# Will this change to a Trainium2 kernel pass its check?

The kernel runs 3 model parts in a row (electra, cnx2, lstm) on the 8 cores of one Trainium2 chip. It is written with Tile and Bass and kept as a source tree under src/, which a build step joins into one file. The check builds it, runs it in the instruction-level simulator with the race detector on, and compares the outputs with a reference. The source before the change passes.

## The change

~~~diff
--- a/src/cnx2/config.py
+++ b/src/cnx2/config.py
@@ -5,5 +5,6 @@
 MAIN, HALO, TAPS = 48, 3, 7
 WINDOW = MAIN + 2 * HALO
 EPS = 1e-6
+HALVES = (slice(0, 3), slice(3, 6))
 WIDTHS = (WINDOW, MAIN)
 
--- a/src/cnx2/conv.py
+++ b/src/cnx2/conv.py
@@ -1,17 +1,24 @@
-from src.common.kit import F32, P
+from src.common.kit import BF, F32, P
 from src.common.norms import row_norm
 from src.common.turns import turn
-from src.cnx2.config import DIM, EPS, KD, MAIN, TAPS
-from src.common.kit import BF
-def run(kit, work, psum, ex, b):
-    nc = kit.nc
-    taken, diag, out = kit.tile(f"taken{b}"), kit.tile(f"diag{b}"), kit.tile(f"h_out{b}")
-    ps = psum.tile([P, 1024], F32, name="conv_ps", tag="two")
-    for a in range(KD):
-        for j in range(TAPS):
-            nc.tensor.matmul(ps[0:MAIN, a * P : (a + 1) * P], lhsT=taken[a][:, j : j + MAIN], rhs=diag[:, a, j, :], start=j == 0, stop=j == TAPS - 1)
+from src.cnx2.config import DIM, EPS, HALVES, KD, MAIN, TAPS
+class Conv:
+    def __init__(self, kit, psum, b):
+        self.kit, self.b = kit, b
+        self.ps = psum.tile([P, 1024], F32, name="conv_ps", tag="two")
+    def run(self, half):
+        taken, diag = self.kit.tile(f"taken{self.b}"), self.kit.tile(f"diag{self.b}")
+        for a in range(half.start, half.stop):
+            for j in range(TAPS):
+                out = self.ps[0:MAIN, a * P : (a + 1) * P]
+                self.kit.nc.tensor.matmul(out, lhsT=taken[a][:, j : j + MAIN], rhs=diag[:, a, j, :], start=j == 0, stop=j == TAPS - 1)
+def send(kit, work, psum, ex, b, conv):
+    nc, out = kit.nc, kit.tile(f"h_out{b}")
     h = work.tile([MAIN, DIM], BF, name="c_h")
-    row_norm(kit, work, h[:], ps[0:MAIN, 0:DIM], kit.tile(f"c_g_a{b}")[:], kit.tile(f"c_b_a{b}")[:], EPS, DIM // 2)
-    nc.vector.tensor_copy(out[:], turn(kit, psum, h[:], KD))
-    ex.gather((kit.h_in[:], out[:], "R p a t -> S p R a t"))
+    row_norm(kit, work, h[:], conv.ps[0:MAIN, 0:DIM], kit.tile(f"c_g_a{b}")[:], kit.tile(f"c_b_a{b}")[:], EPS, DIM // 2)
+    for i, half in enumerate(HALVES):
+        ps = turn(kit, psum, h[:, half.start * P : half.stop * P], KD // 2)
+        copy = nc.scalar.copy if i else nc.vector.tensor_copy
+        copy(out[:, half, :], ps)
+        ex.gather((kit.h_in[:, :, half, :], out[:, half, :], "R p a t -> S p R a t"))
 
--- a/src/cnx2/down.py
+++ b/src/cnx2/down.py
@@ -1,6 +1,6 @@
 from src.common.kit import ALU, F32, P
 from src.cnx2 import grn
-from src.cnx2.config import HALO, KD, KH, MAIN, ROWS, WIDTHS, WINDOW
+from src.cnx2.config import HALO, HALVES, KD, KH, MAIN, ROWS, WIDTHS, WINDOW
 def product(kit, psum, b, hid, a, tag):
     ps = psum.tile([P, 512], F32, name=f"c_down_{tag}", tag=tag)
     for k in range(KH):
@@ -12,7 +12,7 @@
     out = kit.tile(f"y_out{b}")
     kit.nc.gpsimd.memset(out[:, 0, :, 0:HALO], 0.0)
     kit.nc.gpsimd.memset(out[:, 7, :, WINDOW - HALO :], 0.0)
-def partial(kit, work, psum, ex, b):
+def partial(kit, work, psum, ex, b, meanwhile=None):
     nc, plain, out = kit.nc, kit.plain, kit.tile(f"y_out{b}")
     lo = (WIDTHS[b] - MAIN) // 2
     size = grn.sizes(kit, work, b)
@@ -22,28 +22,33 @@
         nc.scalar.copy(plain[:, a, :], product(kit, psum, b, kit.tile(f"hid{b}"), a, "one"))
         if a == 1:
             grn.send(kit, psum, ex, b, size)
-    for a in range(KD):
-        ps = product(kit, psum, b, kit.tile(f"scaled{b}"), a, "one")
-        if a == 0:
-            inverse = grn.inverse(kit, work, psum, b)
-        by_core = lambda x: x.rearrange("p (s t) -> p s t", t=MAIN)
-        nc.vector.scalar_tensor_tensor(out[:, :, a, lo : lo + MAIN], by_core(ps), inverse[:], by_core(plain[:, a, :]), ALU.mult, ALU.add)
-    if lo:
-        nc.scalar.copy(out[:, 1:8, :, 0:lo], out[:, 0:7, :, MAIN : MAIN + lo])
-        nc.vector.tensor_copy(out[:, 0:7, :, lo + MAIN :], out[:, 1:8, :, lo : 2 * lo])
-    ex.scatter((landing(kit, b), out[:], "R p S a t -> S p R a t"))
+            if meanwhile:
+                meanwhile()
+    by_core = lambda x: x.rearrange("p (s t) -> p s t", t=MAIN)
+    for half in HALVES:
+        for a in range(half.start, half.stop):
+            ps = product(kit, psum, b, kit.tile(f"scaled{b}"), a, "one")
+            if a == 0:
+                inverse = grn.inverse(kit, work, psum, b)
+            nc.vector.scalar_tensor_tensor(out[:, :, a, lo : lo + MAIN], by_core(ps), inverse[:], by_core(plain[:, a, :]), ALU.mult, ALU.add)
+        if lo:
+            nc.scalar.copy(out[:, 1:8, half, 0:lo], out[:, 0:7, half, MAIN : MAIN + lo])
+            nc.vector.tensor_copy(out[:, 0:7, half, lo + MAIN :], out[:, 1:8, half, lo : 2 * lo])
+        ex.scatter((landing(kit, b)[:, :, half, :], out[:, :, half, :], "R p S a t -> S p R a t"))
 def reduce(kit, psum, b):
     nc, width = kit.nc, WIDTHS[b]
-    parts, xb, low = landing(kit, b), kit.tile(f"xb{b}"), kit.tile(f"u{b + 1}")
-    ps = psum.tile([P, 512], F32, name="sum_ps", tag="small")
-    total = ps[:, 0 : KD * width].rearrange("p (a t) -> p a t", a=KD)
-    for r in range(8):
-        nc.tensor.matmul(total, lhsT=kit.ident[:], rhs=parts[:, r, :, :], start=r == 0, stop=r == 7)
+    parts, xb, low, totals = landing(kit, b), kit.tile(f"xb{b}"), kit.tile(f"u{b + 1}"), []
     kit.t[f"taken{b + 1}"] = [low[:, a, :] for a in range(KD)]
+    for half in HALVES:
+        ps = psum.tile([P, 512], F32, name="sum_ps", tag="sum")
+        total = ps[:, 0 : KD // 2 * width].rearrange("p (a t) -> p a t", t=width)
+        for r in range(8):
+            nc.tensor.matmul(total, lhsT=kit.ident[:], rhs=parts[:, r, half, :], start=r == 0, stop=r == 7)
+        totals += [total[:, i, :] for i in range(KD // 2)]
+        for a in range(half.start, half.stop):
+            nc.vector.scalar_tensor_tensor(low[:, a, :], totals[a], kit.c_col(f"ls{b}", a), xb[:, a, :], ALU.mult, ALU.add)
+        yield half, totals
+def keep_full(kit, b, totals):
     for a in range(KD):
-        nc.vector.scalar_tensor_tensor(low[:, a, :], total[:, a, :], kit.c_col(f"ls{b}", a), xb[:, a, :], ALU.mult, ALU.add)
-    return total
-def keep_full(kit, b, total):
-    for a in range(KD):
-        kit.nc.vector.scalar_tensor_tensor(kit.x1_full[:, a, :], total[:, a, :], kit.c_col(f"ls{b}", a), kit.tile(f"xb{b}")[:, a, :], ALU.mult, ALU.add)
+        kit.nc.vector.scalar_tensor_tensor(kit.x1_full[:, a, :], totals[a], kit.c_col(f"ls{b}", a), kit.tile(f"xb{b}")[:, a, :], ALU.mult, ALU.add)
 
--- a/src/cnx2/out.py
+++ b/src/cnx2/out.py
@@ -1,12 +1,14 @@
 from src.common.kit import BF, P
-from src.cnx2.config import DIM, KD, MAIN
-def run(kit, psum, ex):
+from src.cnx2.config import DIM, HALVES, KD, MAIN
+def turned(kit, ex, half):
+    ex.gather((kit.y1T_in[:, :, half, :], kit.u2[:, half, :], "R p a t -> S p R a t"))
+def rows(kit, psum, ex):
     nc = kit.nc
-    ex.gather((kit.y1T_in[:], kit.u2[:], "R p a t -> S p R a t"))
     ps = psum.tile([P, 1024], BF, name="turn_ps", tag="one")
     for a in range(KD):
         nc.tensor.transpose(ps[0:MAIN, a * P : (a + 1) * P], kit.u2[:, a, :], kit.ident[:])
     nc.vector.tensor_copy(kit.y1[:], ps[0:MAIN, 0:DIM])
     ex.gather((kit.y1_d, kit.y1[:], "R p d -> S (R p) d"))
-    nc.sync.dma_start(out=kit.outs[1], in_=kit.y1_d)
+def store(kit):
+    kit.store(kit.outs[1], kit.y1_d)
 
--- a/src/cnx2/up.py
+++ b/src/cnx2/up.py
@@ -1,13 +1,14 @@
 from src.common.kit import ACT, ALU, BF, F32, P
-from src.cnx2.config import KD, KH, MAIN, ROWS
+from src.cnx2.config import HALVES, KD, KH, MAIN, ROWS
 def run(kit, work, psum, b):
     nc, w, hid, squares = kit.nc, kit.tile(f"c_w_up{b}"), kit.tile(f"hid{b}"), kit.tile(f"squares{b}")
-    for m in range(KH):
-        ps = psum.tile([P, 512], F32, name="c_up_ps", tag="one")
-        for k in range(KD):
-            nc.tensor.matmul(
-                ps[:, 0:ROWS].rearrange("p (r t) -> p r t", t=MAIN), lhsT=w[:, k, m * P : (m + 1) * P], rhs=kit.h_in[:, :, k, :], start=k == 0, stop=k == KD - 1
-            )
+    banks = [psum.tile([P, 512], F32, name="c_up_ps", tag="one") for _ in range(KH)]
+    for half in HALVES:
+        for m, ps in enumerate(banks):
+            out = ps[:, 0:ROWS].rearrange("p (r t) -> p r t", t=MAIN)
+            for k in range(half.start, half.stop):
+                nc.tensor.matmul(out, lhsT=w[:, k, m * P : (m + 1) * P], rhs=kit.h_in[:, :, k, :], start=k == 0, stop=k == KD - 1)
+    for m, ps in enumerate(banks):
         nc.scalar.activation(hid[:, m, :], ps[:, 0:ROWS], ACT.Gelu_apprx_tanh, bias=kit.c_col(f"b_up{b}", m), scale=1.0)
         dump = work.tile([P, ROWS], BF, name="squared")
         nc.vector.scalar_tensor_tensor(dump[:], hid[:, m, :], 1.0, hid[:, m, :], ALU.mult, ALU.mult, accum_out=squares[:, m : m + 1])
--- a/src/common/kit.py
+++ b/src/common/kit.py
@@ -5,6 +5,7 @@
 AX = mybir.AxisListType
 CORES = 8
 P = 128
+STORE = 1024
 class Kit:
     def __init__(self, tc, ins, outs):
         whole = lambda x: x[(slice(None),) * len(x.shape)]
@@ -21,6 +22,8 @@
         if self._pid is None:
             self._pid = self.nc.sync.partition_id()
         return self._pid
+    def store(self, out, src):
+        self.nc.sync.dma_start(out=out, in_=src, max_dma_last_dim=STORE)
     def tile(self, name):
         return self.t[name] if name in self.t else self.sb[name]
 def rows(start, count):
--- a/src/electra/out.py
+++ b/src/electra/out.py
@@ -3,5 +3,5 @@
     y0 = kit.y0
     ex.gather((kit.y0_d[FIRST:, :], y0[HALO : HALO + MAIN, :], "R p d -> S (R p) d"), (kit.y0_d[0:FIRST, :], y0[WINDOW:OWN, :], "R p d -> S (R p) d"))
 def store(kit):
-    kit.nc.sync.dma_start(out=kit.outs[0], in_=kit.y0_d)
+    kit.store(kit.outs[0], kit.y0_d)
 
--- a/src/lstm/gates.py
+++ b/src/lstm/gates.py
@@ -7,7 +7,7 @@
     nc, x = kit.nc, kit.y1T_in
     for t in range(GROUPS):
         out = tiles[g][:, t * FILL * BATCH : (t + 1) * FILL * BATCH]
-        for k in range(K):
+        for k in sorted(range(K), key=lambda k: k % 6 // 3):
             nc.tensor.matmul(
                 out.rearrange("p (r w) -> p r w", r=2), lhsT=gate_columns(kit.w_in[:, k, :], g, t), rhs=x[:, 2 * q : 2 * q + 2, k % 6, :],
                 start=t == 0 and k == 0, stop=False, skip_group_check=True,
--- a/src/lstm/leave.py
+++ b/src/lstm/leave.py
@@ -15,5 +15,5 @@
     nc.vector.tensor_tensor(y2[:], v[:], kit.l_norm[:, 2, :], ALU.add)
     ex.gather((landing(kit, q), y2[:], "R (g i) c -> S (R i) (g c)", dict(i=PIECE)))
 def store(kit, q):
-    kit.nc.sync.dma_start(out=kit.outs[2][q * CHUNK * BATCH : (q + 1) * CHUNK * BATCH, :], in_=landing(kit, q))
+    kit.store(kit.outs[2][q * CHUNK * BATCH : (q + 1) * CHUNK * BATCH, :], landing(kit, q))
 
--- a/src/schedule.py
+++ b/src/schedule.py
@@ -6,8 +6,9 @@
 from src.common.psum import Banks
 from src.common.stream import Stream
 from src.electra import attention, ffn, load as electra_load, mix, out as electra_out, plan as electra_plan, qkv
-from src.cnx2 import conv, down, enter, load as cnx2_load, out as cnx2_out, plan as cnx2_plan, taps, up
-from src.cnx2.config import BLOCKS, HALO, KD, MAIN, WINDOW
+from src.cnx2 import down, enter, load as cnx2_load, out as cnx2_out, plan as cnx2_plan, taps, up
+from src.cnx2.config import BLOCKS, HALO, HALVES, KD, MAIN, WINDOW
+from src.cnx2.conv import Conv, send
 from src.lstm import load as lstm_load, plan as lstm_plan, start, tables
 from src.electra.config import HEAD, OWN
 from src.lstm.config import BATCH, CHUNK, CHUNKS, DIM, TRAIL
@@ -15,7 +16,7 @@
 ENGINES = {getattr(mybir.EngineType, x) for x in ("PE", "Activation", "DVE", "Pool", "SP")}
 def run(tc, ins, outs):
     kit = Kit(tc, ins, outs)
-    ex = Exchange(kit, 34)
+    ex = Exchange(kit, 40)
     with tc.tile_pool(name="arena", bufs=1) as pool, tc.tile_pool(name="work", bufs=2) as work, tc.tile_pool(name="banks", bufs=1, space=bass.MemoryType.PSUM) as banks:
         kit.sb = Arena(pool, consts.buffers() + electra_plan.buffers() + cnx2_plan.buffers() + lstm_plan.buffers())
         psum = Banks(banks)
@@ -56,38 +57,47 @@
     taps.build(kit, 0, range(3, 6))
     ffn.down(kit, work, psum)
     stream.run(cnx2_load.rest(kit))
-    electra_out.send(kit, ex)
 def second_layer(kit, ex, work, psum, stream):
     nc = kit.nc
-    psum.use(one=[0, 1, 2, 3], two=[4], small=[6])
+    psum.use(one=[0, 1, 2], sum=[3, 6], two=[4], small=[6])
     enter.run(kit, psum)
-    enter.residual(kit, 0, kit.taken0, 0, WINDOW, masked=True)
+    conv = Conv(kit, psum, 0)
+    for half in HALVES:
+        conv.run(half)
     for b in range(BLOCKS):
-        conv.run(kit, work, psum, ex, b)
+        send(kit, work, psum, ex, b, conv)
         if b == 0:
+            enter.residual(kit, 0, kit.taken0, 0, WINDOW, masked=True)
             taps.build(kit, 1, range(2))
             taps.build(kit, 1, range(2, 3), nc.scalar)
         else:
             tables.build(kit, work, psum)
             tables.norm_vectors(kit, psum)
-            down.keep_full(kit, 0, total)
+            down.keep_full(kit, 0, totals)
             enter.residual(kit, 1, [kit.x1_full[:, a, :] for a in range(KD)], HALO, MAIN)
             start.run(kit, psum)
         warm.spin(kit, psum, 6)
         up.run(kit, work, psum, b)
-        down.partial(kit, work, psum, ex, b)
         if b == 0:
+            stream.hold(kit.hid0[0:1, 0, 0:16])
+            stream.run(lstm_load.feed_forward(kit))
+        down.partial(kit, work, psum, ex, b, meanwhile=None if b else lambda: electra_out.send(kit, ex))
+        if b == 0:
+            electra_out.store(kit)
             taps.build(kit, 1, range(3, 5))
             taps.build(kit, 1, range(5, 6), nc.scalar)
+            conv = Conv(kit, psum, 1)
         warm.spin(kit, psum, 7)
-        total = down.reduce(kit, psum, b)
-        if b == 0:
-            electra_out.store(kit)
-            stream.run(lstm_load.feed_forward(kit))
-    cnx2_out.run(kit, psum, ex)
+        for half, totals in down.reduce(kit, psum, b):
+            if b == 0:
+                conv.run(half)
+            else:
+                cnx2_out.turned(kit, ex, half)
+    cnx2_out.rows(kit, psum, ex)
 def third_layer(kit, ex, work, psum, stream):
     psum.use(gates_a=[0, 1], gates_b=[2, 3], one=[4, 5, 6])
     for q in range(CHUNKS):
         stream.run(lstm_load.residual(kit, q))
+    cnx2_out.store(kit)
     Pipeline(kit, work, psum, ex).run()
 
~~~

## Review

The diff gives up.run KH tiles of tag "one" before any reader, keeps Conv.ps open across other code, and adds tag "sum" on banks 3 and 6. Question: which lines of src/ take PSUM tiles or set the banks of a tag, and with which tags?

~~~text
$ grep -rnE 'psum\.tile\(|psum\.use\(|turn\(kit|class Banks|^KH|^KD|KH,|KH =|Exchange\(' src
src/electra/mix.py:8:    ps = psum.tile([P, 512], F32, name="o_ps", tag="one")
src/electra/config.py:3:KD = DIM // 128
src/electra/config.py:4:KH = HID // 128
src/electra/plan.py:3:from src.electra.config import DIM, HEAD, HID, KD, KH, OWN, ROWS, SPREAD, TILES
src/electra/plan.py:20:        Buffer("e_w_down", [P, KH, DIM], BF, "start", "ffn"),
src/electra/plan.py:30:        Buffer("e_hid", [P, KH, OWN], BF, "ffn", "ffn"),
src/electra/attention.py:11:        ps = self.ps[i] = self.psum.tile([P, 1024], F32, name="score_ps", tag="two")
src/electra/attention.py:25:        self.turned[i] = turn(kit, self.psum, p[:, 0 : SPLIT * P], SPLIT, tag="low"), turn(kit, self.psum, p[:, SPLIT * P :], TILES - SPLIT, tag="high")
src/electra/attention.py:35:        mix = self.psum.tile([P, 1024], F32, name="mix_ps", tag="mix")
src/electra/ffn.py:4:from src.electra.config import DIM, EPS, KD, KH, OWN
src/electra/ffn.py:7:    nc.vector.tensor_copy(kit.x1T[:], turn(kit, psum, kit.x1[:], KD))
src/electra/ffn.py:9:        ps = psum.tile([P, 512], F32, name="up_ps", tag="one")
src/electra/ffn.py:15:    ps = psum.tile([P, 512], F32, name="down_ps", tag="one")
src/electra/qkv.py:7:        ps = turn(kit, psum, kit.tile(f"x_sb{i}")[:], KD)
src/electra/qkv.py:13:        ps = psum.tile([P, 512], F32, name="qk_ps", tag="one")
src/electra/qkv.py:20:    ps = psum.tile([P, 512], F32, name="v_ps", tag="low")
src/cnx2/down.py:3:from src.cnx2.config import HALO, KD, KH, MAIN, ROWS, WIDTHS, WINDOW
src/cnx2/down.py:5:    ps = psum.tile([P, 512], F32, name=f"c_down_{tag}", tag=tag)
src/cnx2/down.py:38:    ps = psum.tile([P, 512], F32, name="sum_ps", tag="small")
src/cnx2/grn.py:13:    ps = psum.tile([P, 512], F32, name="size_ps", tag="small")
src/cnx2/grn.py:19:    ps = psum.tile([P, 512], F32, name="size_ps", tag="small")
src/cnx2/config.py:4:KD, KH = DIM // 128, HID // 128
src/cnx2/plan.py:3:from src.cnx2.config import BLOCKS, DIM, HID, KD, KH, MAIN, ROWS, TAPS, WIDTHS, WINDOW
src/cnx2/plan.py:22:            Buffer(f"c_w_down{b}", [P, KH, DIM], BF, "enter", f"down{b}"),
src/cnx2/plan.py:27:            Buffer(f"hid{b}", [P, KH, ROWS], BF, f"up{b}", f"down{b}"),
src/cnx2/plan.py:28:            Buffer(f"scaled{b}", [P, KH, ROWS], BF, f"up{b}", f"down{b}"),
src/cnx2/conv.py:9:    ps = psum.tile([P, 1024], F32, name="conv_ps", tag="two")
src/cnx2/conv.py:15:    nc.vector.tensor_copy(out[:], turn(kit, psum, h[:], KD))
src/cnx2/enter.py:6:    ps = turn(kit, psum, kit.y0[0:WINDOW, :], 4)
src/cnx2/up.py:2:from src.cnx2.config import KD, KH, MAIN, ROWS
src/cnx2/up.py:6:        ps = psum.tile([P, 512], F32, name="c_up_ps", tag="one")
src/cnx2/out.py:6:    ps = psum.tile([P, 1024], BF, name="turn_ps", tag="one")
src/schedule.py:18:    ex = Exchange(kit, 34)
src/schedule.py:37:    psum.use(one=[0, 1, 2, 3, 4, 5, 6])
src/schedule.py:44:    psum.use(two=[0, 2], mix=[4], low=[6], high=[7])
src/schedule.py:46:    psum.use(one=[0, 1, 2, 3, 4, 5, 6])
src/schedule.py:62:    psum.use(one=[0, 1, 2, 3], two=[4], small=[6])
src/schedule.py:89:    psum.use(gates_a=[0, 1], gates_b=[2, 3], one=[4, 5, 6])
src/common/warm.py:3:    bank = psum.tile([P, 512], F32, name="idle_bank", tag="idle")
src/common/psum.py:4:class Banks:
(60 lines in all)
~~~

The printed lines list tile takers and bank sets at src/schedule.py:62 and 89; class Banks stands at src/common/psum.py:4. Question: how does Banks map the tag "two" of 1024 F32 and the tags sharing bank 6 onto tiles, and in what order are slots reused?

~~~text
$ cat -n src/common/psum.py | sed -n '1,40p'
1	from concourse import mybir
2	BANK = 2048
3	IDLE = 7
4	class Banks:
5	    def __init__(self, pool):
6	        self.pool, self.rings, self.turn = pool, {}, {}
7	    def use(self, **rings):
8	        self.rings = {"idle": [IDLE]} | rings
9	        self.turn = dict.fromkeys(self.rings, 0)
10	    def tile(self, shape, dtype, name, tag):
11	        ring = self.rings[tag]
12	        first = ring[self.turn[tag] % len(ring)]
13	        self.turn[tag] += 1
14	        size = mybir.dt.size(dtype)
15	        assert shape[1] * size % BANK == 0
16	        return self.pool.tile(shape, dtype, name=name, offset=first * BANK)
~~~

Banks.tile rotates through the ring of its tag and places at first * 2048, so "two" at 4 takes banks 4 and 5 and "sum" meets "small" on 6. Question: what does turn contain?

~~~text
$ grep -rnE . src/common/turns.py
1:from src.common.kit import BF, P
2:def turn(kit, psum, src, count, width=P, tag="one", size=1024):
3:    n = src.shape[0]
4:    ps = psum.tile([P, size], BF, name="turn_ps", tag=tag)
5:    for i in range(count):
6:        kit.nc.tensor.transpose(ps[0:width, i * n : (i + 1) * n], src[:, i * width : (i + 1) * width], kit.ident[0:n, 0:n])
7:    return ps[0:width, 0 : count * n].rearrange("p (c n) -> p c n", c=count)
~~~

Question: in what order do lines 30 to 95 of src/schedule.py, before the change, run the steps around the second layer?

~~~text
$ cat -n src/schedule.py | sed -n '30,95p'
30	            stream = Stream(kit)
31	            first_layer(kit, ex, work, psum, stream)
32	            second_layer(kit, ex, work, psum, stream)
33	            third_layer(kit, ex, work, psum, stream)
34	def first_layer(kit, ex, work, psum, stream):
35	    stream.run(electra_load.first(kit))
36	    consts.build(kit)
37	    psum.use(one=[0, 1, 2, 3, 4, 5, 6])
38	    warm.spin(kit, psum, 8)
39	    columns = [electra_load.vectors(kit), cnx2_load.vectors(kit), lstm_load.vectors(kit)]
40	    for c in columns:
41	        stream.run(c.loads("act"))
42	    stream.run(electra_load.own_rows(kit) + electra_load.rest(kit) + lstm_load.back(kit))
43	    qkv.run(kit, psum)
44	    psum.use(two=[0, 2], mix=[4], low=[6], high=[7])
45	    attention.run(kit, work, psum)
46	    psum.use(one=[0, 1, 2, 3, 4, 5, 6])
47	    mix.send(kit, ex)
48	    stream.hold(kit.mix_in[0:1, 0, 0:16])
49	    stream.run(cnx2_load.first(kit) + lstm_load.small(kit) + lstm_load.drive(kit))
50	    for c in columns[1:]:
51	        c.turn(psum)
52	    taps.build(kit, 0, range(3))
53	    warm.spin(kit, psum, 6)
54	    mix.run(kit, work, psum)
55	    ffn.up(kit, psum)
56	    taps.build(kit, 0, range(3, 6))
57	    ffn.down(kit, work, psum)
58	    stream.run(cnx2_load.rest(kit))
59	    electra_out.send(kit, ex)
60	def second_layer(kit, ex, work, psum, stream):
61	    nc = kit.nc
62	    psum.use(one=[0, 1, 2, 3], two=[4], small=[6])
63	    enter.run(kit, psum)
64	    enter.residual(kit, 0, kit.taken0, 0, WINDOW, masked=True)
65	    for b in range(BLOCKS):
66	        conv.run(kit, work, psum, ex, b)
67	        if b == 0:
68	            taps.build(kit, 1, range(2))
69	            taps.build(kit, 1, range(2, 3), nc.scalar)
70	        else:
71	            tables.build(kit, work, psum)
72	            tables.norm_vectors(kit, psum)
73	            down.keep_full(kit, 0, total)
74	            enter.residual(kit, 1, [kit.x1_full[:, a, :] for a in range(KD)], HALO, MAIN)
75	            start.run(kit, psum)
76	        warm.spin(kit, psum, 6)
77	        up.run(kit, work, psum, b)
78	        down.partial(kit, work, psum, ex, b)
79	        if b == 0:
80	            taps.build(kit, 1, range(3, 5))
81	            taps.build(kit, 1, range(5, 6), nc.scalar)
82	        warm.spin(kit, psum, 7)
83	        total = down.reduce(kit, psum, b)
84	        if b == 0:
85	            electra_out.store(kit)
86	            stream.run(lstm_load.feed_forward(kit))
87	    cnx2_out.run(kit, psum, ex)
88	def third_layer(kit, ex, work, psum, stream):
89	    psum.use(gates_a=[0, 1], gates_b=[2, 3], one=[4, 5, 6])
90	    for q in range(CHUNKS):
91	        stream.run(lstm_load.residual(kit, q))
92	    Pipeline(kit, work, psum, ex).run()
~~~

Turn takes "one" as its default tag; src/schedule.py:71-75 runs tables.build and norm_vectors before keep_full reads the totals. Hazards: ring "one" shrinks to three banks, totals span 3 and 6, Conv.ps stays open on 4-5, halves on the Exchange, max_dma_last_dim. Question: which banks do the tables take?

~~~text
$ cat -n src/lstm/tables.py | sed -n '1,40p'
1	from src.common.kit import ALU, AX, BF, F32, P
2	from src.lstm.config import CELLS, PIECE
3	def build(kit, work, psum):
4	    nc = kit.nc
5	    same = work.tile([P, PIECE], F32, name="same_row")
6	    nc.vector.tensor_reduce(same[:], kit.ident[:].rearrange("p (r i) -> p i r", i=PIECE), axis=AX.X, op=ALU.add)
7	    nc.vector.tensor_scalar(kit.mean8[:].rearrange("p (r i) -> p r i", i=PIECE), same[:].unsqueeze(1).to_broadcast([P, 8, PIECE]), 0.125, None, ALU.mult)
8	    nc.vector.memset(kit.spread[:], 0.0)
9	    nc.vector.tensor_copy(kit.spread[:, 112:128], same[:])
10	    ps = psum.tile([P, 1024], BF, name="turn_ps", tag="one")
11	    summed, core = work.tile([P, 8], F32, name="core_sum"), work.tile([P, 8], BF, name="same_core")
12	    nc.vector.tensor_reduce(summed[:], kit.ident[:].rearrange("p (r i) -> p r i", i=PIECE), axis=AX.X, op=ALU.add)
13	    nc.vector.tensor_copy(core[:], summed[:])
14	    nc.tensor.transpose(ps[0:8, 0:P], core[:], kit.ident[:])
15	    nc.vector.tensor_copy(kit.pick8[:], ps[0:8, 0:P])
16	def norm_vectors(kit, psum):
17	    for i in range(3):
18	        ps = psum.tile([P, 512], F32, name="norm8_ps", tag="one")
19	        kit.nc.tensor.matmul(ps[:, 0:CELLS], lhsT=kit.pick8[:], rhs=kit.norm8[:, i, :], start=True, stop=True)
20	        kit.nc.vector.tensor_copy(kit.l_norm[:, i, :], ps[:, 0:CELLS])
21	def columns_of(kit, r):
22	    return kit.spread[:, 112 - PIECE * r : 240 - PIECE * r]
~~~

The tables use "one" alone (src/lstm/tables.py:10,18), so they stay off 3 and 6. src/cnx2/plan.py has phased buffers; the diff moves conv 1, xb0, feed_forward and the y0 send between phases. Question: which phases bound the buffers of that plan?

~~~text
$ cat -n src/cnx2/plan.py | sed -n '1,60p'
1	from src.common.arena import Buffer
2	from src.common.kit import BF, F32, P
3	from src.cnx2.config import BLOCKS, DIM, HID, KD, KH, MAIN, ROWS, TAPS, WIDTHS, WINDOW
4	def buffers():
5	    out = [
6	        Buffer("c_rows", [P, P], BF, "start", "mix"),
7	        Buffer("c_cols", [P, P], F32, "start", "leave"),
8	        Buffer("edge", [P, WINDOW], F32, "start", "conv0"),
9	        Buffer("u0", [P, 4, WINDOW], BF, "enter", "conv0"),
10	        Buffer("x1_full", [P, KD, WINDOW], F32, "down0", "conv1"),
11	        Buffer("y1", [MAIN, DIM], BF, "leave", "tail"),
12	        Buffer("y1T_in", [P, 8, KD, MAIN], BF, "start", "tail"),
13	        Buffer("plain", [P, KD, ROWS], F32, "up0", "down1"),
14	    ]
15	    for b in range(BLOCKS):
16	        w = WIDTHS[b]
17	        last = "leave" if b else "down1"
18	        out += [
19	            Buffer(f"c_g_a{b}", [MAIN, DIM], BF, "start", f"conv{b}"),
20	            Buffer(f"c_b_a{b}", [MAIN, DIM], BF, "start", f"conv{b}"),
21	            Buffer(f"c_w_up{b}", [P, KD, HID], BF, "enter" if b else "start", f"up{b}"),
22	            Buffer(f"c_w_down{b}", [P, KH, DIM], BF, "enter", f"down{b}"),
23	            Buffer(f"diag{b}", [P, KD, TAPS, P], BF, "conv0" if b else "start", f"conv{b}"),
24	            Buffer(f"bl{b}", [P, KD], F32, "enter", f"down{b}"),
25	            Buffer(f"xb{b}", [P, KD, w], F32, "enter" if b == 0 else "conv1", f"down{b}"),
26	            Buffer(f"h_out{b}", [P, KD, MAIN], BF, f"conv{b}", f"up{b}"),
27	            Buffer(f"hid{b}", [P, KH, ROWS], BF, f"up{b}", f"down{b}"),
28	            Buffer(f"scaled{b}", [P, KH, ROWS], BF, f"up{b}", f"down{b}"),
29	            Buffer(f"squares{b}", [P, KH], F32, f"up{b}", f"up{b}"),
30	            Buffer(f"size_out{b}", [1, 1], F32, f"up{b}", f"down{b}"),
31	            Buffer(f"size_in{b}", [1, 8, 1], F32, "start", "tail"),
32	            Buffer(f"y_out{b}", [P, 8, KD, w], BF, f"down{b}", last),
33	            Buffer(f"u{b + 1}", [P, KD, w], BF, f"down{b}", last),
34	        ]
35	    return out
~~~

The diff adds a stream.hold, moves feed_forward and the y0 send and raises Exchange to 40. Question: in src/, where are Arena, Exchange, Stream, hold, the phase list, the arena buffer of y0 and the HID values defined?

~~~text
$ grep -rnE 'class (Arena|Exchange|Stream|Buffer)|def (hold|feed_forward|gather|scatter|run|residual|store|send|inverse|spin|swap|row_norm)\b|^(DIM|HID|PHASES|STAGES|ORDER|K|ROWS|BLOCKS)\b|Buffer\("(y0|y1|u2|x1_full|mix_in|w_ff|ff|l_)|"(y0|y0_d|y1_d|y1|h_in|y_in)"' src
src/electra/mix.py:4:def send(kit, ex):
src/electra/mix.py:6:def run(kit, work, psum):
src/electra/config.py:1:ROWS, DIM, HID, HEAD = 640, 512, 2048, 64
src/electra/plan.py:31:        Buffer("y0", [OWN, DIM], BF, "ffn", "tail"),
src/electra/attention.py:34:    def run(self):
src/electra/attention.py:50:def run(kit, work, psum):
src/electra/qkv.py:4:def run(kit, psum):
src/electra/out.py:2:def send(kit, ex):
src/electra/out.py:5:def store(kit):
src/cnx2/grn.py:11:def send(kit, psum, ex, b, size):
src/cnx2/grn.py:17:def inverse(kit, work, psum, b):
src/cnx2/config.py:1:ROWS, DIM, HID = 384, 768, 384
src/cnx2/config.py:3:BLOCKS = 2
src/cnx2/plan.py:10:        Buffer("x1_full", [P, KD, WINDOW], F32, "down0", "conv1"),
src/cnx2/plan.py:11:        Buffer("y1", [MAIN, DIM], BF, "leave", "tail"),
src/cnx2/plan.py:12:        Buffer("y1T_in", [P, 8, KD, MAIN], BF, "start", "tail"),
src/cnx2/conv.py:6:def run(kit, work, psum, ex, b):
src/cnx2/enter.py:4:def run(kit, psum):
src/cnx2/enter.py:9:def residual(kit, b, sources, lo, n, masked=False):
src/cnx2/up.py:3:def run(kit, work, psum, b):
src/cnx2/out.py:3:def run(kit, psum, ex):
src/schedule.py:16:def run(tc, ins, outs):
src/schedule.py:25:        ex.landing_in_dram("y0_d", [640, 512], BF)
src/schedule.py:26:        ex.landing_in_dram("y1_d", [384, 768], BF)
src/common/warm.py:2:def spin(kit, psum, count, cols=512):
src/common/arena.py:2:STAGES = (
src/common/arena.py:7:class Buffer:
src/common/arena.py:35:class Arena:
src/common/stream.py:2:class Stream:
src/common/stream.py:13:    def hold(self, sign):
src/common/stream.py:15:    def run(self, loads):
src/common/zone.py:10:    kit.t["h_in"] = take(8 * blocks).rearrange("p (r a t) -> p r a t", r=8, t=48)
src/common/zone.py:11:    kit.t["y_in"] = take(8 * width)
src/common/exchange.py:4:class Exchange:
src/common/exchange.py:22:    def gather(self, *parts):
src/common/exchange.py:24:    def scatter(self, *parts):
src/common/norms.py:2:def row_norm(kit, pool, out, v, gain, bias, eps, chunk):
src/lstm/step.py:5:def run(kit, work, ex, tiles, i):
src/lstm/config.py:3:ORDER = (0, 2, 1)
src/lstm/config.py:5:K = DIM // 128
(53 lines in all)
~~~

HID is 384 at src/cnx2/config.py:1, so KH is 3 and fills ring "one" exactly, and the phases go up to "tail". Exchange stands at src/common/exchange.py:4. Question: what does each gather or scatter take from the count that rises from 34 to 40, and which semaphores do its writers and waiters use?

~~~text
$ cat -n src/common/exchange.py | sed -n '1,70p'
1	from contextlib import contextmanager
2	from src.common.kit import CORES
3	GROUP = [list(range(CORES))]
4	class Exchange:
5	    def __init__(self, kit, sems):
6	        self.kit, self.count, self.landings, self.cc = kit, sems, [], None
7	    def landing(self, *names):
8	        self.landings += [self.kit.sb[name] for name in names]
9	    def landing_in_dram(self, name, shape, dtype):
10	        self.kit.t[name] = self.kit.nc.dram_tensor(name, shape, dtype)[:, :]
11	        self.landings.append(self.kit.t[name])
12	    @contextmanager
13	    def open(self):
14	        with self.kit.tc.collective(replica_groups=GROUP, shared_outs=[x[:] for x in self.landings], sems=self.count) as cc:
15	            self.cc, self.free = cc, list(cc.sems)
16	            yield
17	    def _send(self, parts, form):
18	        sem, total = self.free.pop(0), 0
19	        for out, src, pattern, *sizes in parts:
20	            total += self.cc.remote_dma_broadcast_einops(out, src, remote_sem=sem, sizes=sizes[0] if sizes else None, **{form: pattern})
21	        self.cc.wait_inc(sem, total, acquire=[part[0] for part in parts])
22	    def gather(self, *parts):
23	        self._send(parts, "repeat")
24	    def scatter(self, *parts):
25	        self._send(parts, "rearrange")
~~~

Each send pops its own semaphore (src/common/exchange.py:18), and the diff adds five sends: two in conv, two in down, one in out. The diff also moves feed_forward from after reduce to before down.partial of block 0. Question: what phases do the buffers in src/lstm have?

~~~text
$ grep -rnE 'def feed_forward|def residual|def drive|def small|def back|Buffer\(|feed_forward|return \[|Load\(|kit\.(w_|l_)|"act"|"sp"|"pool"' src/lstm
src/lstm/gates.py:5:    return [psum.tile([P, 512], F32, name=tag, tag=tag) for tag in TAGS]
src/lstm/gates.py:12:                out.rearrange("p (r w) -> p r w", r=2), lhsT=gate_columns(kit.w_in[:, k, :], g, t), rhs=x[:, 2 * q : 2 * q + 2, k % 6, :],
src/lstm/gates.py:23:                tiles[g][:, lo : lo + BATCH], lhsT=gate_columns(kit.w_back[:, k, :], g, t), rhs=state, start=False, stop=k == K - 1, skip_group_check=True
src/lstm/norm.py:22:    nc.vector.scalar_tensor_tensor(mid[:], v[:], mean[:], kit.l_norm[:, 0, :], ALU.subtract, ALU.mult)
src/lstm/norm.py:23:    nc.vector.scalar_tensor_tensor(h[:], mid[:], rstd[:], kit.l_norm[:, 1, :], ALU.mult, ALU.add)
src/lstm/tables.py:20:        kit.nc.vector.tensor_copy(kit.l_norm[:, i, :], ps[:, 0:CELLS])
src/lstm/mlp.py:8:            nc.tensor.matmul(ps[:, 0:P].rearrange("p (s i) -> p s i", i=PIECE), lhsT=kit.w_mup[:, k, m * P : (m + 1) * P], rhs=h[:, :, k, :], start=k == 0, stop=k == K - 1)
src/lstm/mlp.py:9:        nc.scalar.activation(hid[:, m, :], ps[:, 0:P], ACT.Relu, bias=kit.l_col("b_mup", m), scale=1.0)
src/lstm/mlp.py:15:            nc.tensor.matmul(ps[:], lhsT=hid[:, k, :], rhs=kit.w_mdown[:, k, n * 512 : (n + 1) * 512], start=k == 0, stop=k == KH - 1)
src/lstm/project.py:8:        nc.tensor.matmul(rows[st], lhsT=kit.ones_row[:, 0:BATCH], rhs=kit.l_b_o[:], start=True, stop=False)
src/lstm/project.py:12:            nc.tensor.matmul(rows[st], lhsT=kit.trail[:, CHUNK * q + st, col : col + BATCH], rhs=kit.l_w_o[:, k, :], start=False, stop=k == K - 1)
src/lstm/plan.py:6:        Buffer("l_rows", [P, P], BF, "start", "mix"),
src/lstm/plan.py:7:        Buffer("l_cols", [P, P], F32, "start", "tail"),
src/lstm/plan.py:8:        Buffer("w_back", [P, K, GATES], BF, "start", "steps"),
src/lstm/plan.py:9:        Buffer("w_in", [P, K, GATES], BF, "start", "steps"),
src/lstm/plan.py:10:        Buffer("b_in", [1, GATES], BF, "start", "steps"),
src/lstm/plan.py:11:        Buffer("h0", [BATCH, DIM], BF, "start", "drive"),
src/lstm/plan.py:12:        Buffer("c0", [BATCH, CELLS], BF, "start", "drive"),
src/lstm/plan.py:13:        Buffer("h0T", [P, K, BATCH], BF, "start", "steps"),
src/lstm/plan.py:14:        Buffer("cell", [P, WIDE], F32, "start", "steps"),
src/lstm/plan.py:15:        Buffer("zone", [P, STEPS * TRAIL], BF, "start", "tail"),
src/lstm/plan.py:16:        Buffer("l_w_o", [P, K, CELLS], BF, "enter", "tail"),
src/lstm/plan.py:17:        Buffer("l_b_o", [1, CELLS], BF, "start", "tail"),
src/lstm/plan.py:18:        Buffer("w_mup", [P, K, HID], BF, "enter", "tail"),
src/lstm/plan.py:19:        Buffer("w_mdown", [P, KH, DIM], BF, "enter", "tail"),
src/lstm/plan.py:20:        Buffer("norm8", [8, 3, CELLS], BF, "start", "up0"),
src/lstm/plan.py:21:        Buffer("pick8", [8, P], BF, "enter", "up0"),
src/lstm/plan.py:22:        Buffer("l_norm", [P, 3, CELLS], BF, "start", "tail"),
src/lstm/plan.py:23:        Buffer("spread", [P, 240], BF, "start", "tail"),
src/lstm/plan.py:24:        Buffer("mean8", [P, P], F32, "start", "tail"),
src/lstm/plan.py:28:            Buffer(f"x_cols{q}", [P, CELLS], BF, "drive", "tail"),
src/lstm/plan.py:29:            Buffer(f"o_out{q}", [P, CELLS], F32, "steps", "tail"),
src/lstm/plan.py:30:            Buffer(f"o_in{q}", [P, CELLS], F32, "start", "tail"),
src/lstm/plan.py:31:            Buffer(f"y2_{q}", [P, CELLS], BF, "steps", "tail"),
src/lstm/plan.py:35:            Buffer(f"hT_out{q}", [P, K, PIECE], BF, "steps", "tail"),
src/lstm/plan.py:36:            Buffer(f"hT_in{q}", [P, 8, K, PIECE], BF, "start", "tail"),
src/lstm/plan.py:37:            Buffer(f"m_hid{q}", [P, KH, P], BF, "steps", "tail"),
src/lstm/plan.py:38:            Buffer(f"part_out{q}", [P, DIM], BF, "steps", "tail"),
src/lstm/plan.py:39:            Buffer(f"part_in{q}", [P, DIM], BF, "start", "tail"),
src/lstm/leave.py:15:    nc.vector.tensor_tensor(y2[:], v[:], kit.l_norm[:, 2, :], ALU.add)
(53 lines in all)
~~~

w_mup and w_mdown span "enter" to "tail" (src/lstm/plan.py:18-19); which of them feed_forward loads was not printed. Instead norm8 and pick8 end at "up0" (lines 20-21), while tables run in block 1. Question: how does the Arena place buffers, and does it order a use beyond the last stage?

~~~text
$ cat -n src/common/arena.py | sed -n '1,60p'
1	from concourse import mybir
2	STAGES = (
3	    "start", "qkv", "attend", "mix", "ffn", "enter", "conv0", "up0", "down0", "conv1", "up1", "down1", "leave", "drive", "steps", "tail",
4	)
5	ALIGN = 32
6	CAPACITY = 176 * 1024
7	class Buffer:
8	    def __init__(self, name, shape, dtype, born, dies):
9	        self.name, self.shape, self.dtype = name, list(shape), dtype
10	        self.born, self.dies = STAGES.index(born), STAGES.index(dies)
11	        size = mybir.dt.size(dtype)
12	        for d in shape[1:]:
13	            size *= d
14	        self.size, self.offset = -(-size // ALIGN) * ALIGN, None
15	def place(buffers):
16	    placed = []
17	    for b in buffers:
18	        at = 0
19	        for other in sorted(placed, key=lambda o: o.offset):
20	            together = other.born <= b.dies and b.born <= other.dies
21	            if together and at < other.offset + other.size and other.offset < at + b.size:
22	                at = other.offset + other.size
23	        b.offset = at
24	        placed.append(b)
25	    return max(b.offset + b.size for b in buffers)
26	def assign(buffers):
27	    life = lambda b: b.dies - b.born
28	    orders = (lambda b: -b.size, lambda b: -life(b) * b.size, lambda b: (-life(b), -b.size), lambda b: (b.born, -b.size), lambda b: (-b.dies, -b.size))
29	    keys = [lambda b, key=key: (life(b) < len(STAGES) - 1, key(b)) for key in orders]
30	    best = min(keys, key=lambda key: place(sorted(buffers, key=key)))
31	    top = place(sorted(buffers, key=best))
32	    need = max(sum(b.size for b in buffers if b.born <= s <= b.dies) for s in range(len(STAGES)))
33	    assert top <= CAPACITY, f"the arena needs {top} bytes a partition, {need} at the fullest stage"
34	    return top
35	class Arena:
36	    def __init__(self, pool, plans):
37	        self.pool, self.tiles = pool, {}
38	        self.plan = {b.name: b for b in plans}
39	        assert len(self.plan) == len(plans), "a name is planned twice"
40	        self.top = assign(plans)
41	    def __getitem__(self, name):
42	        if name not in self.tiles:
43	            b = self.plan[name]
44	            self.tiles[name] = self.pool.tile(b.shape, b.dtype, name=name, offset=b.offset)
45	        return self.tiles[name]
~~~

The function place fixes offsets from sizes and the stages born and dies (src/common/arena.py:15-25) and nothing there orders a later use; xb0 "enter" to "down0", u0 "enter" to "conv0" and edge "start" to "conv0" cover their moved use. Question: do lines 1-40 of src/cnx2/enter.py change taken0 in residual, which the diff puts after conv 0?

~~~text
$ cat -n src/cnx2/enter.py | sed -n '1,40p'
1	from src.common.kit import ALU, P
2	from src.common.turns import turn
3	from src.cnx2.config import KD, WINDOW
4	def run(kit, psum):
5	    nc, t = kit.nc, kit.t
6	    ps = turn(kit, psum, kit.y0[0:WINDOW, :], 4)
7	    nc.vector.tensor_tensor(kit.u0[:], ps, kit.edge[:].unsqueeze(1).to_broadcast([P, 4, WINDOW]), ALU.mult)
8	    t["taken0"] = [kit.u0[:, a % 4, :] for a in range(KD)]
9	def residual(kit, b, sources, lo, n, masked=False):
10	    nc = kit.nc
11	    bl, xb = kit.tile(f"bl{b}"), kit.tile(f"xb{b}")
12	    nc.vector.tensor_tensor(bl[:], kit.c_col.span(f"b_down{b}"), kit.c_col.span(f"ls{b}"), ALU.mult)
13	    for a in range(KD):
14	        if masked:
15	            nc.vector.scalar_tensor_tensor(xb[:, a, :], sources[a][:, lo : lo + n], bl[:, a : a + 1], kit.edge[:], ALU.add, ALU.mult)
16	        else:
17	            nc.vector.tensor_scalar(xb[:, a, :], sources[a][:, lo : lo + n], bl[:, a : a + 1], None, ALU.add)
~~~

src/cnx2/enter.py:9-17 writes bl and xb, not taken0 or u0, so conv 0 sees the same input. Left open are the new argument max_dma_last_dim=1024 and 40 semaphores for the collective. Question: does lib/ accept that argument in dma_start, with which limits, and does it limit sems?

~~~text
$ grep -rnE 'max_dma_last_dim|sems: int|sems=|len\(sems|num_sems|MAX_SEM|def collective|max_sem|def wait_inc|acquire:' lib/concourse
(library or docs, not printed)
~~~

The first 40 of 100 matching lines in lib/ did not show max_dma_last_dim, and show no limit that was tied to this collective; both stay open, as do landing in src/cnx2/down.py and the bodies of start and stream. PSUM, semaphore supply within the kernel and arena phases were followed on printed lines. Question: does the changed kernel pass the check?

## Verdict

1. The change halves conv, up, reduce and their exchanges, moves residual 0, feed_forward and the y0 send, and resizes PSUM rings. 2. Heaviest risk: the block 0 totals, formerly one tile in bank 6, now lie in 3 and 6 until keep_full. The turns take "one" (src/common/turns.py:2), as do the tables (src/lstm/tables.py:10,18), now banks 0-2; conv takes 4-5, spin idle 7 (src/common/psum.py:3,8). The grn tiles of block 1 on 6 follow keep_full. The totals survive. 3. up.run holds KH = 384/128 = 3 banks, exactly the ring; each bank accumulates its own group, with start at k 0 and stop at k 5. 4. Conv 1 holds 4-5 through reduce, which uses 3 and 6; taken1 is set before the first yield and each half is written before its matmuls. 5. Each send pops its own semaphore (src/common/exchange.py:18): at most 34 before, five more now, at most 39 of 40. 6. Residual leaves u0 alone (src/cnx2/enter.py:9-17); u0 and edge live through conv0, y0 to tail. 7. A next-block h send needs both reduce halves, hence every core's y, so h_in and the landing are likely read before they are rewritten. 8. Open: max_dma_last_dim and collective limits in lib/, landing, and the buffers that feed_forward loads; weighed as likely harmless.

Forecast: passes.

## The check

~~~text
tile_stack_electra_cnx2_lstm.py: 44 modules, 1139 lines
Relative error of output 0 in the simulator: 3.222e-03
Relative error of output 1 in the simulator: 4.461e-03
Relative error of output 2 in the simulator: 5.330e-03
1 passed
~~~

## What the pass rests on

The answer is that the check passed with the three outputs within tolerance. The safety candidate is ring "one" at 0-2 with totals in 3 and 6 until keep_full (src/schedule.py psum.use). Question: what do docs/ say that Tile does when a pool tile is placed by offset over an older tile that still has readers ahead?

~~~text
$ grep -rnE 'offset=|overlap|released|uninitialized|potentially conflicting' docs
(library or docs, not printed)
~~~

The hits point to docs/trainium-docs/programming-models/02-tile.md, lines 48 to 65, on offset tiles that overlap and their first writes. Question: what does that page say happens to a read of the older tile that comes later in the program than the newer tile's first write?

~~~text
$ cat -n docs/trainium-docs/programming-models/02-tile.md | sed -n '44,72p'
(library or docs, not printed)
~~~

02-tile.md:48 answers for tiles placed by offset=: a newer tile's first write waits for the last use of the older tiles sharing its bytes. Question: may the scheduler move an instruction ahead of an earlier one on the same engine, so that keep_full could come before a blocked turn?

~~~text
$ grep -rnE 'manual_schedule|program order|reorder|priorit|scheduler|Deadlock' docs/trainium-docs/programming-models/02-tile.md
(library or docs, not printed)
~~~

02-tile.md lines 110 and 184 answer that the default scheduler may reorder an engine, while manual_schedule keeps the written order per listed engine. The diff's context prints a set ENGINES in src/schedule.py. Question: does run put the second layer inside a manual_schedule region with those engines?

~~~text
$ cat -n src/schedule.py | sed -n '14,36p'
14	from src.lstm.config import BATCH, CHUNK, CHUNKS, DIM, TRAIL
15	from src.lstm.pipeline import Pipeline
16	ENGINES = {getattr(mybir.EngineType, x) for x in ("PE", "Activation", "DVE", "Pool", "SP")}
17	def run(tc, ins, outs):
18	    kit = Kit(tc, ins, outs)
19	    ex = Exchange(kit, 40)
20	    with tc.tile_pool(name="arena", bufs=1) as pool, tc.tile_pool(name="work", bufs=2) as work, tc.tile_pool(name="banks", bufs=1, space=bass.MemoryType.PSUM) as banks:
21	        kit.sb = Arena(pool, consts.buffers() + electra_plan.buffers() + cnx2_plan.buffers() + lstm_plan.buffers())
22	        psum = Banks(banks)
23	        zone.lay_out(kit, heads=HEAD, own=OWN, blocks=KD * MAIN, width=KD * WINDOW, trail=TRAIL)
24	        ex.landing("zone", "size_in0", "size_in1", "y1T_in")
25	        ex.landing(*[f"o_in{q}" for q in range(CHUNKS)], *[f"{name}{q}" for q in range(2) for name in ("hT_in", "part_in")])
26	        ex.landing_in_dram("y0_d", [640, 512], BF)
27	        ex.landing_in_dram("y1_d", [384, 768], BF)
28	        for q in range(CHUNKS - 1):
29	            ex.landing_in_dram(f"y2_d{q}", [CHUNK * BATCH, DIM], BF)
30	        with ex.open(), tc.manual_schedule(engines=ENGINES):
31	            stream = Stream(kit)
32	            first_layer(kit, ex, work, psum, stream)
33	            second_layer(kit, ex, work, psum, stream)
34	            third_layer(kit, ex, work, psum, stream)
35	def first_layer(kit, ex, work, psum, stream):
36	    stream.run(electra_load.first(kit))
~~~

src/schedule.py:16 and 30 answer that the three layers stand in one manual_schedule region with PE, Activation, DVE, Pool and SP, so each keeps its written order. Question: with bank 3 back in ring "one", do the block 0 totals that keep_full reads late still let the turns and tables of block 1 start?

Bank 3 was taken out of ring "one" so that the first-half totals of block 0 stay there until keep_full without holding up other tiles. With bank 3 back in the ring, the two turns of send, the one tile of tables.build and the three of norm_vectors are six successive "one" tiles before keep_full, so one lands on bank 3. Its first PE write must wait for keep_full on DVE. DVE, in written order, has the table copies before keep_full, and they need that PE work. The build should refuse this cycle as a deadlock.

~~~diff
--- a/src/schedule.py
+++ b/src/schedule.py
@@ -59,7 +59,7 @@
     stream.run(cnx2_load.rest(kit))
 def second_layer(kit, ex, work, psum, stream):
     nc = kit.nc
-    psum.use(one=[0, 1, 2], sum=[3, 6], two=[4], small=[6])
+    psum.use(one=[0, 1, 2, 3], sum=[3, 6], two=[4], small=[6])
     enter.run(kit, psum)
     conv = Conv(kit, psum, 0)
     for half in HALVES:
~~~

The build should stop with a deadlock from Tile's scheduler, before any core runs: a PE transpose into turn_ps of block 1, or a later table tile, likely waits for the slot of sum_ps, still held for keep_full.

~~~text
tile_stack_electra_cnx2_lstm.py: 44 modules, 1139 lines
E   concourse.bass_interp.DeadlockException: Deadlock detected!
E   Tile x_cols0_1441 (needed by I-3547, InstRemoteWaitInc from src/common/stream.py:10) is waiting for a slot of tag 'offset=86688 bytes=384 bufs=1 align_bytes=32' of pool 'arena' (bufs=1); live tiles on the bytes of that tag's free slots: plain_975.
E   Tile turn_ps_1188 (needed by I-1189, InstMatmult from src/common/turns.py:6) is waiting for a slot of tag 'offset=6144 bytes=2048 bufs=1 align_bytes=32' of pool 'banks' (bufs=1); all of that tag's slots are held by sum_ps_1102.
E   If the tiles on a line above must be live at the same time, raise bufs= for their tag or give some of them another tag.
E   If tiles on the same bytes must be live at the same time, give one of them other bytes, for example with offset= or a larger ring window.
Core 0 deadlocked waiting for tile slot x_cols0_1441 (space=SB, bytes=49152, tag=Some("offset=86688 bytes=384 bufs=1 align_bytes=32_arena_95")) in I-3547
Core 0 deadlocked waiting for tile slot turn_ps_1188 (space=PSUM, bytes=262144, tag=Some("offset=6144 bytes=2048 bufs=1 align_bytes=32_banks_101")) in I-1189
(cores stuck: [0]; every core's waits and its program are in check.log)
1 failed
~~~

## Why

The change passes with the block 0 totals of down.reduce in sum_ps tiles on banks 3 and 6 until down.keep_full, while ring "one" in src/schedule.py has banks 0 to 2. The turns of send and the tiles of src/lstm/tables.py, written before keep_full, take "one". With bank 3 put back into that ring, the build deadlocked: the transpose at src/common/turns.py:6 waited for the slot at offset 6144, bank 3, held by sum_ps. keep_full still had to read it on DVE, behind the copies at src/lstm/tables.py:15 and 20, which need PE work written behind that transpose. These runs isolate no other part of the change.

In these sources, the totals held where their banks lay outside ring "one" (6 before the change, 3 and 6 after), and the build deadlocked where bank 3 served both.

Read before the verdict: src/common/psum.py:1-40, src/schedule.py:30-95, src/lstm/tables.py:1-40, src/cnx2/plan.py:1-60, src/common/exchange.py:1-70, src/common/arena.py:1-60, src/cnx2/enter.py:1-40.
